# Will this change to a Trainium2 kernel pass its check?

The kernel runs 4 model parts in a row (moonenc, mixerb, ret350, qwenmoe) on the 8 cores of one Trainium2 chip. It is written with Tile and Bass and kept as a source tree under src/, which a build step joins into one file. The check builds it, runs it in the instruction-level simulator with the race detector on, and compares the outputs with a reference. The source before the change passes.

## The change

~~~diff
--- a/src/common/exchange.py
+++ b/src/common/exchange.py
@@ -8,12 +8,14 @@
     return tc.collective(replica_groups=GROUPS, shared_outs=landing, sems=len(LANES))
 def gather(k, lane, out, src, pattern, sizes=None):
     sem = k.cc.sems[LANES.index(lane)]
+    k.sources[lane] = src
     inc = k.cc.remote_dma_broadcast_einops(out, src, remote_sem=sem, repeat=pattern, sizes=sizes)
-    k.landed[lane] = k.cc.wait_inc(sem, inc, acquire=[out])
+    k.cc.wait_inc(sem, inc, acquire=[out])
 def scatter(k, lane, out, src, pattern, sizes=None):
     sem = k.cc.sems[LANES.index(lane)]
+    k.sources[lane] = src
     inc = k.cc.remote_dma_broadcast_einops(out, src, remote_sem=sem, rearrange=pattern, sizes=sizes)
-    k.landed[lane] = k.cc.wait_inc(sem, inc, acquire=[out])
+    k.cc.wait_inc(sem, inc, acquire=[out])
 def route(arm, r):
     peer = get_cc_xor_peer_info(arm.logical, (arm.logical ^ r) % CORES, node_id_4=arm.node_id_4)
     return {"pid": peer.peer_pid, "routing_id": peer.peer_routing_id, "dma_engine_mask": peer.peer_dma_mask}
--- a/src/common/norm.py
+++ b/src/common/norm.py
@@ -32,7 +32,7 @@
     power(k, s, col[0:n, 1:2], col[0:n, 0:1])
     nc.vector.wait_ge(s.pool, pool + 1)
     nc.vector.tensor_scalar(diag, k.c["ident32"][0:n, 0:n], col[0:n, 1:2], None, op0=ALU.mult).then_inc(s.dve, 1)
-    warm.fill(k, 4, spare)
+    warm.fill(k, 3, spare)
     nc.tensor.wait_ge(s.dve, dve + 2)
     nc.tensor.matmul(ps[:, 0:n], k.c["ones32"][0:n, :], diag, start=True, stop=True).then_inc(s.pe, 1)
 
--- a/src/common/stream.py
+++ b/src/common/stream.py
@@ -1,11 +1,14 @@
-from concourse import mybir
 RING = 16
 def ring(tc):
     return [tc.alloc_semaphore(f"ring{i}") for i in range(RING)]
 def pieces(whole, src, n=1):
     w = whole.shape[1] // n
     return [(whole, whole[:, w * i : w * i + w], src[:, w * i : w * i + w]) for i in range(n)]
-def issue(k, engine, loads, after=None):
+def issue(k, engine, loads, go=None, sent=None):
+    if go:
+        engine.keepalive_nop([engine.lower_ap(k.sources[go])])
+    if sent:
+        engine.clobber_nop([engine.lower_ap(k.sources[sent])])
     at, first = 0, k.streamed
     k.streamed += len(loads)
     while at < len(loads):
@@ -13,11 +16,8 @@
         while n < len(loads) and loads[n][0] is loads[at][0]:
             n += 1
         done = {(k.ring[(first + i) % RING], 16): [loads[at][0]] for i in range(at, n)}
-        with k.tc.tile_critical(name=f"load{first + at}", done=done) as section:
+        with k.tc.tile_critical(name=f"load{first + at}", done=done):
             for i in range(at, n):
                 engine.dma_start(out=loads[i][1], in_=loads[i][2]).then_inc(k.ring[(first + i) % RING], 16)
-        if after is not None and at == 0:
-            sync = mybir.DependencyInfo(mybir.DependencyClass.Sync, mybir.DependencyReason.DATA)
-            k.tc.add_manual_dep(section, k.landed[after].ins.name, sync, reason="the exchange goes first")
         at = n
 
--- a/src/common/transposes.py
+++ b/src/common/transposes.py
@@ -1,8 +1,7 @@
-def blocks(nc, out, src, ident, width, strided=False):
-    rows, first, n = src.shape[0], src.start_partition(), src.shape[1] // width
+def blocks(nc, out, src, ident, width, starts=None):
+    rows, first = src.shape[0], src.start_partition()
     eye = ident[first : first + rows, first : first + rows]
-    by_block = src.rearrange("t (p b) -> t b p", b=n) if strided else src.rearrange("t (b p) -> t b p", b=n)
-    for i in range(n):
-        last = nc.tensor.transpose(out[:, i, :], by_block[:, i, :], eye)
+    for i, at in enumerate(starts or range(0, src.shape[1], width)):
+        last = nc.tensor.transpose(out[:, i, :], src[:, at : at + width], eye)
     return last
 
--- a/src/mixerb/channels.py
+++ b/src/mixerb/channels.py
@@ -11,7 +11,7 @@
     nc.vector.wait_ge(s.dve, 1)
     norm.moments(k, s, [x2[:, 0:384], x2[:, 384:768]], EPS, 1)
     norm.apply(k, s, x2, t["hm2"], 1)
-    warm.fill(k, 10, 2)
+    warm.fill(k, 6, 2)
     nc.tensor.wait_ge(s.dve, 6)
     for j in range(2):
         transposes.blocks(nc, flips[j], t["hm2"][:, 384 * j : 384 * j + 384], k.c["ident"], 128).then_inc(s.pe, 1)
--- a/src/moonenc/config.py
+++ b/src/moonenc/config.py
@@ -8,8 +8,10 @@
 EPS = 1e-05
 SCALE = 0.138675049
 OWN = 80
-KB = 104
+KB = 128
 NB = 4
+STARTS = (0, 128, 256, 288)
+USED = (slice(0, 128),) * 3 + (slice(96, 128),)
 FB = 13
 CHUNKS = 5
 SEGMENTS = [(0, 32, 128), (32, 32, 384), (64, 16, 0)]
--- a/src/moonenc/ffn.py
+++ b/src/moonenc/ffn.py
@@ -1,6 +1,6 @@
 from src.common.consts import pick
 from src.common.types import ACT, ALU
-from src.moonenc.config import FB, NB, OWN, WIDTH
+from src.moonenc.config import FB, NB, OWN, USED, WIDTH
 GROUPS = [(0, 5), (5, 9), (9, 13)]
 def emit(k, s, t, w, i, whole, to, done):
     nc, a = k.nc, k.arena
@@ -9,12 +9,12 @@
     for g, (lo, hi) in enumerate(GROUPS):
         ps = banks[g][:, 0 : (hi - lo) * OWN]
         by_block = ps.rearrange("p (m t) -> p m t", t=OWN)
-        nc.tensor.matmul(by_block, t["b_up"][:, i, :], pick(k.c, FB, lo, hi, OWN), start=True, stop=False, skip_group_check=True)
+        nc.tensor.matmul(by_block, t["b_up"][:, i, :], pick(k.c, 128, lo, hi, OWN), start=True, stop=False, skip_group_check=True)
         for m in range(lo, hi):
-            for b in range(NB):
-                lhs = w["w_up"][:, b, m * 128 : m * 128 + 128]
+            for b, rows in enumerate(USED):
+                lhs = w["w_up"][rows, b, m * 128 : m * 128 + 128]
                 cols = ps[:, (m - lo) * OWN : (m - lo) * OWN + OWN]
-                mm = nc.tensor.matmul(cols, lhs, t["hT"][:, b, 0:OWN], start=False, stop=b == NB - 1, skip_group_check=True)
+                mm = nc.tensor.matmul(cols, lhs, t["hT"][rows, b, 0:OWN], start=False, stop=b == NB - 1, skip_group_check=True)
         mm.then_inc(s.pe, 1)
         nc.scalar.wait_ge(s.pe, g + 1)
         nc.scalar.activation(t["hid"][:, lo:hi, 0:OWN], by_block, ACT.Gelu_apprx_tanh).then_inc(s.act, 1)
--- a/src/moonenc/load.py
+++ b/src/moonenc/load.py
@@ -1,21 +1,24 @@
 from concourse import bass
 from src.common import stream
 from src.common.types import ALU
-from src.moonenc.config import CHUNKS, KB, SEGMENTS
+from src.moonenc.config import CHUNKS, FB, KB, NB, SEGMENTS, USED, WIDTH
 def tokens(k, engines, pids, dst):
     for i, (at, n, first) in enumerate(SEGMENTS):
         src = k.ins["moonenc_x"][bass.ds(first + pids[i % 2] * n, n), :]
         engines[i % 2].dma_start(out=dst[at : at + n, :], in_=src)
 def weights(k, w, i):
     out = []
+    last, full = USED[NB - 1], KB * (NB - 1)
     for n in ("w_k", "w_q", "w_v", "w_o", "w_up"):
-        out += stream.pieces(w[n], k.ins["moonenc_" + n][i].rearrange("(p b) n -> p b n", p=KB), 2 if n == "w_up" else 1)
+        src = k.ins["moonenc_" + n][i]
+        out.append((w[n], w[n][:, 0 : NB - 1, :], src[0:full, :].rearrange("(b p) n -> p b n", p=KB)))
+        out.append((w[n], w[n][last, NB - 1, :], src[full:WIDTH, :]))
     return out + stream.pieces(w["w_down"], k.ins["moonenc_w_down"][i].rearrange("(b p) n -> p b n", p=128))
 def gains(k, engine, t):
     for j, n in enumerate(("moonenc_g_a", "moonenc_g_m")):
         engine.dma_start(out=t["gain_rows"][2 * j : 2 * j + 2, :], in_=k.ins[n][:, :])
 def biases(k, t):
-    k.nc.sync.dma_start(out=t["b_up"], in_=k.ins["moonenc_b_up"].rearrange("l (m p) -> m l p", p=128))
+    k.nc.sync.dma_start(out=t["b_up"][0:FB], in_=k.ins["moonenc_b_up"].rearrange("l (m p) -> m l p", p=128))
     k.nc.sync.dma_start(out=t["b_down"], in_=k.ins["moonenc_b_down"].rearrange("(o l) n -> o l n", o=1))
 def turns(k, engine, t):
     for n in ("cos", "sin"):
--- a/src/moonenc/normed.py
+++ b/src/moonenc/normed.py
@@ -1,13 +1,13 @@
 from src.common import norm, transposes, warm
 from src.common.types import ALU
-from src.moonenc.config import EPS, KB, NB, OWN
-def emit(k, s, t, x, gain, done, first=(0, 0, 0), fillers=13, rows=None):
+from src.moonenc.config import EPS, KB, NB, OWN, STARTS
+def emit(k, s, t, x, gain, done, first=(0, 0, 0), fillers=9, rows=None):
     nc, a, (pe, dve, pool) = k.nc, k.arena, first
     ps = a.bank16(0, 0)[0:KB, 0 : NB * OWN].rearrange("p (b t) -> p b t", t=OWN)
     norm.moments(k, s, [x], EPS, dve)
     if rows is not None:
         turned = a.bank16(0, 1)[0:KB, 0 : NB * 4].rearrange("p (b g) -> p b g", g=4)
-        transposes.blocks(nc, turned, rows, k.c["ident"], KB, strided=True).then_inc(s.pe, 1)
+        transposes.blocks(nc, turned, rows, k.c["ident"], KB, STARTS).then_inc(s.pe, 1)
         pe, dve = pe + 1, dve + 1
         nc.vector.wait_ge(s.pe, pe)
         nc.vector.tensor_copy(t["gain"].rearrange("p j l b -> p b (j l)"), turned).then_inc(s.dve, 1)
@@ -15,7 +15,7 @@
     norm.apply(k, s, x, t["h"], pool + 1)
     warm.fill(k, fillers, 2)
     nc.tensor.wait_ge(s.dve, dve + 4)
-    transposes.blocks(nc, ps, t["h"], k.c["ident"], KB, strided=True).then_inc(s.pe, 1)
+    transposes.blocks(nc, ps, t["h"], k.c["ident"], KB, STARTS).then_inc(s.pe, 1)
     nc.vector.wait_ge(s.pe, pe + 1)
     nc.vector.tensor_tensor(t["hT"][:, :, 0:OWN], ps, gain.unsqueeze(2).to_broadcast([KB, NB, OWN]), op=ALU.mult).then_inc(s.dve, 1)
     nc.tensor.wait_ge(s.dve, dve + 5)
--- a/src/moonenc/output.py
+++ b/src/moonenc/output.py
@@ -1,16 +1,16 @@
 from src.common import transposes
 from src.common.types import ALU
-from src.moonenc.config import KB, NB, OWN, WIDTH
+from src.moonenc.config import KB, NB, OWN, STARTS, USED, WIDTH
 def emit(k, s, t, w, done):
     nc, a = k.nc, k.arena
     flip = a.bank16(1, 1)[0:KB, 0 : NB * OWN].rearrange("p (b t) -> p b t", t=OWN)
     out = a.bank(1, 0)[:, 0:WIDTH]
-    transposes.blocks(nc, flip, w["mix_all"], k.c["ident"], KB, strided=True).then_inc(s.pe, 1)
+    transposes.blocks(nc, flip, w["mix_all"], k.c["ident"], KB, STARTS).then_inc(s.pe, 1)
     nc.vector.wait_ge(s.pe, 1)
     nc.vector.tensor_copy(t["hT"][:, :, 0:OWN], flip).then_inc(s.dve, 1)
     nc.tensor.wait_ge(s.dve, 1)
-    for b in range(NB):
-        mm = nc.tensor.matmul(out, t["hT"][:, b, :], w["w_o"][:, b, :], start=b == 0, stop=b == NB - 1)
+    for b, rows in enumerate(USED):
+        mm = nc.tensor.matmul(out, t["hT"][rows, b, :], w["w_o"][rows, b, :], start=b == 0, stop=b == NB - 1)
     mm.then_inc(s.pe, 1)
     nc.vector.wait_ge(s.pe, 2)
     nc.vector.tensor_tensor(t["x"], out[0:OWN], t["x"], op=ALU.add).then_inc(s.dve, 1)
--- a/src/moonenc/plan.py
+++ b/src/moonenc/plan.py
@@ -15,7 +15,7 @@
     ("turn_c", [128, CHUNKS, ROT], BF16),
     ("turn_s", [128, CHUNKS, ROT], BF16),
     ("gain", [KB, 2, 2, NB], BF16),
-    ("b_up", [FB, 2, 128], BF16),
+    ("b_up", [128, 2, 128], BF16),
     ("b_down", [1, 2, WIDTH], BF16),
 ]
 HAND = [
--- a/src/moonenc/qkv.py
+++ b/src/moonenc/qkv.py
@@ -1,11 +1,11 @@
-from src.moonenc.config import HEAD, NB, OWN, WIDTH
+from src.moonenc.config import HEAD, NB, OWN, USED, WIDTH
 def emit(k, s, t, w, done, first=(0, 0)):
     nc, a, (pe, dve) = k.nc, k.arena, first
     banks = {"w_k": a.bank(1, 0), "w_q": a.bank(1, 1), "w_v": a.bank(2, 0)}
     out = {n: t["qkv"][:, :, HEAD * i : HEAD * i + HEAD] for i, n in enumerate(("w_q", "w_k", "w_v"))}
     for n, ps in banks.items():
-        for b in range(NB):
-            mm = nc.tensor.matmul(ps[:, 0:WIDTH], t["hT"][:, b, :], w[n][:, b, :], start=b == 0, stop=b == NB - 1)
+        for b, rows in enumerate(USED):
+            mm = nc.tensor.matmul(ps[:, 0:WIDTH], t["hT"][rows, b, :], w[n][rows, b, :], start=b == 0, stop=b == NB - 1)
         mm.then_inc(s.pe, 1)
     nc.vector.wait_ge(s.pe, pe + 1)
     nc.vector.tensor_copy(out["w_k"], by_head(banks["w_k"])).then_inc(s.dve, 1)
--- a/src/moonenc/run.py
+++ b/src/moonenc/run.py
@@ -3,7 +3,7 @@
 from src.moonenc.config import BLOCK, CHUNKS, HEAD
 def start(k, t, w):
     k.nc.vector.memset(t["hT"], 0.0)
-    k.nc.vector.memset(t["hid"], 0.0)
+    k.nc.vector.memset(t["b_up"], 0.0)
     k.nc.vector.memset(t["qkv"][:, :, 3 * HEAD : BLOCK], 1.0)
     with ticks.section(k, "encoder_start") as done:
         normed.emit(k, k.ticks[0], t, t["x16"], t["gain"][:, 0, 0, :], done, fillers=2, rows=t["gain_rows"])
@@ -11,6 +11,7 @@
     send_heads(k, t, w, 0)
     k.nc.vector.memset(t["qT"], 0.0)
     k.nc.vector.memset(t["kT"], 0.0)
+    k.nc.gpsimd.memset(t["hid"], 0.0)
     k.nc.vector.tensor_copy(t["x"], t["x16"])
 def send_heads(k, t, w, i):
     how = "R (j i) (S e) -> S (R i) j e"
--- a/src/moonenc/turn.py
+++ b/src/moonenc/turn.py
@@ -16,7 +16,7 @@
         nc.vector.tensor_tensor(t2[:, :, :, :, i], pairs[:, :, :, :, 1 - i], sn, op=ALU.mult).then_inc(s.dve, 1)
     nc.vector.wait_ge(s.dve, 3)
     nc.vector.tensor_tensor(t["qk"][:, :, :, 0:ROT], t["t1"], t["t2"], op=ALU.add).then_inc(s.dve, 1)
-    warm.fill(k, 6, 3)
+    warm.fill(k, 4, 3)
     nc.tensor.wait_ge(s.dve, 4)
     nc.tensor.wait_ge(s.act, 1)
     for j in (1, 0):
--- a/src/ret350/ffn.py
+++ b/src/ret350/ffn.py
@@ -27,7 +27,7 @@
             nc.scalar.activation(t["sq"][:, at], x2[i], ACT.Square).then_inc(s.act, 1)
             at = slice(4 - 4 * i, 8 - 4 * i)
             nc.vector.tensor_tensor(t["xg"][:, at], x2[1 - i], gain[:, at].unsqueeze(2).to_broadcast([128, 4, OWN]), op=ALU.mult).then_inc(s.dve, 1)
-        warm.fill(k, 5, 1)
+        warm.fill(k, 3, 1)
         nc.tensor.wait_ge(s.act, 2)
         norm.columns(k, s, ps, [t["sq"][:, b, :] for b in range(RB)], t["col"], 1 / WIDTH, EPS_RMS, 1, 2, 0, 1)
         nc.vector.wait_ge(s.pe, 3)
@@ -35,7 +35,7 @@
             at = slice(4 * j, 4 * j + 4)
             each = ps[:, 0:OWN].unsqueeze(1).to_broadcast([128, 4, OWN])
             nc.vector.tensor_tensor(t["hrT"][:, at], t["xg"][:, at], each, op=ALU.mult).then_inc(s.dve, 1)
-        warm.fill(k, 3, 1)
+        warm.fill(k, 2, 1)
         nc.tensor.wait_ge(s.dve, 6)
         for g in range(2):
             ps = a.bank(1, g)
--- a/src/ret350/load.py
+++ b/src/ret350/load.py
@@ -11,7 +11,7 @@
     out = []
     for n in names:
         src = k.ins["ret350_" + n].rearrange("(b p) n -> p b n", p=128)
-        out += stream.pieces(t["r" + n], src, {"w_up": 2, "w_down": 4}.get(n, 1))
+        out += stream.pieces(t["r" + n], src, {"w_up": 4, "w_down": 4}.get(n, 1))
     return out
 def turns(k, t):
     nc, a, half = k.nc, k.arena, k.half
--- a/src/ret350/mix.py
+++ b/src/ret350/mix.py
@@ -27,7 +27,7 @@
     norm.power(k, s, by_u[:, 3, :], by_u[:, 2, :])
     for u in range(2):
         ps = a.bank16(0, u)[:, 0:512].rearrange("p (j q) -> p j q", q=128)
-        warm.fill(k, 5 - 4 * u, 1)
+        warm.fill(k, 4 - 3 * u, 1)
         nc.tensor.wait_ge(s.dve, 3 * u + 3)
         transposes.blocks(nc, ps, t["m"][:, u, :], k.c["ident"], 128).then_inc(s.pe, 1)
         nc.vector.wait_ge(s.pe, 3 + u)
--- a/src/ret350/rows.py
+++ b/src/ret350/rows.py
@@ -9,7 +9,7 @@
     nc.vector.wait_ge(y.act, 1)
     nc.vector.tensor_tensor(sq, x, x, op=ALU.mult).then_inc(s.dve, 1)
     nc.vector.tensor_tensor(xg, x, t["rg_a"].unsqueeze(2).to_broadcast([128, NB, OWN]), op=ALU.mult).then_inc(s.dve, 1)
-    warm.fill(k, 6, 2)
+    warm.fill(k, 3, 2)
     nc.tensor.wait_ge(s.dve, dve + 1)
     squares = [sq[:, b % NB, :] for b in range(RB)]
     norm.columns(k, s, ps, squares, t["col"], 1 / WIDTH, EPS_RMS, pe, dve + 2, pool, 2)
--- a/src/schedule.py
+++ b/src/schedule.py
@@ -21,7 +21,7 @@
         self.arena = arena.Arena(self.nc)
         self.c = self.arena.pack(arena.CONST, arena.SMALL_MOONENC, consts.plan())
         self.warm = tc.alloc_semaphore("warm")
-        self.landed, self.credits = {}, {}
+        self.sources, self.credits = {}, {}
         self.streamed = 0
         self.rows_of_columns = self.arena.pack(arena.LAND - 512, arena.LAND, columns.plan_rows())["col_rows"]
         self.ticks, self.ring = ticks.alloc(tc), stream.ring(tc)
@@ -43,7 +43,7 @@
         tables.load(k, ACT.Exp)
         moonenc_load.tokens(k, (nc.sync, nc.scalar), (k.pid, at_act), me["x16"])
         moonenc_load.gains(k, nc.scalar, me)
-        stream.issue(k, nc.sync, l0[0:3])
+        stream.issue(k, nc.sync, l0[0:6])
         moonenc_load.turns(k, nc.scalar, me)
         ret350_load.decay(k, nc.scalar, rt)
         k.half = nc.vector.partition_id() % 2
@@ -54,42 +54,43 @@
         moonenc.start(k, me, layers[0])
         moonenc_load.tables(k, me)
         ret350_load.gaps(k, rt)
-        warm.run(k, 10, 3)
-        stream.issue(k, nc.sync, l0[3:], after="qkv0")
+        warm.run(k, 7, 3)
         moonenc_load.biases(k, me)
+        stream.issue(k, nc.sync, l0[6:], go="qkv0")
         columns.load(k, nc.sync, k.rows_of_columns)
         columns.load_own(k, nc.sync, k.rows_of_columns, k.ins["mixerb_b_td0"], own)
         ret350_load.small(k, rt)
         moonenc.heads_out(k, me, layers[0], 0)
         ret350_load.fade(k, rt, (0, 1, 2))
         tables.load(k, ACT.Gelu_apprx_tanh)
-        warm.run(k, 12, 3)
-        stream.issue(k, nc.sync, l1, after="heads0")
+        warm.run(k, 6, 3)
+        stream.issue(k, nc.sync, l1, go="heads0")
         mixerb_load.small(k, mx)
         qwenmoe_load.small(k, qw)
+        stream.issue(k, nc.sync, lm[0:4])
         moonenc.layer_to_layer(k, me, *layers)
         tables.load(k, ACT.Exp)
         ret350_load.fade(k, rt, (3,))
         columns.turn(k, k.rows_of_columns)
-        warm.run(k, 12, 3)
-        stream.issue(k, nc.sync, lm[0:6], after="qkv1")
+        warm.run(k, 9, 3)
+        stream.issue(k, nc.sync, lm[4:8], go="qkv1")
         moonenc.heads_out(k, me, layers[1], 1)
         tables.load(k, ACT.Gelu_apprx_tanh)
         ret350_load.turns(k, rt)
-        warm.run(k, 10, 3)
-        stream.issue(k, nc.sync, lm[6:11], after="heads1")
+        warm.run(k, 6, 3)
+        stream.issue(k, nc.sync, lm[8:13], go="heads1")
         with ticks.section(k, "encoder_mixer") as done:
             moonenc.rest(k, me, layers[1], 1, mx["xm"], mx["xm"][:, 0:416], done)
             mixerb_rows.emit(k, k.ticks[0], mx, done, first=2)
         mixerb.send_rows(k, mx)
         ret350_load.pick_rows(k, rt)
         mixerb.prepare(k, mx)
-        stream.issue(k, nc.sync, lm[11:12], after="rows")
-        warm.run(k, 33, 3)
+        stream.issue(k, nc.sync, lm[13:14], go="rows")
+        warm.run(k, 12, 3)
         mixerb.channels_out(k, mx)
-        stream.issue(k, nc.sync, lm[12:] + lr[0:5], after="chans")
+        stream.issue(k, nc.sync, lr[0:6], go="chans")
         qwenmoe_load.tables(k, qw)
-        warm.run(k, 18, 3)
+        warm.run(k, 10, 3)
         with ticks.section(k, "mixer_ret") as done:
             mixerb.up(k, mx, done)
             ret350_load.fold_rows(k, k.ticks[3], rt, ("w_k", "w_q"), done)
@@ -98,12 +99,12 @@
             mixerb.flip(k, mx, done)
         ret350.send_rows(k, rt)
         ret350.fold_late(k, rt)
-        warm.run(k, 20, 3)
-        stream.issue(k, nc.sync, lr[5:9], after="hr")
-        stream.issue(k, nc.sync, qwenmoe_load.weight(k, qw, "w_k", "raw"))
+        warm.run(k, 14, 3)
+        stream.issue(k, nc.sync, lr[6:12], sent="hr")
         ret350.retain(k, rt)
-        warm.run(k, 17, 0)
-        stream.issue(k, nc.sync, lr[9:], after="po1")
+        warm.run(k, 12, 0)
+        stream.issue(k, nc.sync, qwenmoe_load.weight(k, qw, "w_k", "raw"), sent="po1")
+        stream.issue(k, nc.sync, lr[12:])
         stream.issue(k, nc.sync, qwenmoe_load.weight(k, qw, "w_q", "raw_q"))
         stream.issue(k, nc.sync, qwenmoe_load.weight(k, qw, "w_v", "raw_v"))
         ret350.up(k, rt, mx["y1T"])
@@ -117,14 +118,14 @@
             qwenmoe.rows_out(k, qw, rt["y2T"], done)
             ret350.flip(k, rt, done)
         qwenmoe.send_rows(k, qw)
-        stream.issue(k, nc.sync, qwenmoe_load.weight(k, qw, "w_o", "qw_o"), after="n")
-        warm.run(k, 20, 3)
+        stream.issue(k, nc.sync, qwenmoe_load.weight(k, qw, "w_o", "qw_o"), sent="n")
+        warm.run(k, 14, 3)
         qwenmoe_load.fold_q(k, k.ticks[0], qw)
         exchange.store(k, [y0, y1])
         qwenmoe.residual_out(k, qw, rt["y2"])
         exchange.give_credit(k, "credit", k.rows[0])
         qwenmoe.attend(k, qw)
-        warm.run(k, 11, 2)
+        warm.run(k, 18, 2)
         y2 = exchange.rows_to_rank0(k, "y2", 0, rt["y2"], k.outs[2], ret350_config.SEGMENTS)
         exchange.to_rank0(k, [y2], credit="credit")
         exchange.store(k, [y2])
~~~

## Review

The diff drops FB from the shape of the tile b_up, changes KB to 128 and blocks to STARTS 0, 128, 256, 288. This look starts from the hunk of src/moonenc/plan.py: which tiles carry KB, NB and FB shapes, and where in the arena do they lie?

~~~text
$ cat -n src/moonenc/plan.py | sed -n '1,70p'
1	from src.common import arena
2	from src.common.types import BF16, F32
3	from src.moonenc.config import BLOCK, CHUNKS, FB, FF, HEAD, HEADS, KB, NB, OWN, ROT, TOKENS, WIDTH
4	WEIGHTS = [
5	    ("w_q", [KB, NB, WIDTH], BF16),
6	    ("w_k", [KB, NB, WIDTH], BF16),
7	    ("w_v", [KB, NB, WIDTH], BF16),
8	    ("w_o", [KB, NB, WIDTH], BF16),
9	    ("w_up", [KB, NB, FF], BF16),
10	    ("w_down", [128, FB, WIDTH], BF16),
11	]
12	SMALL = [
13	    ("cos", [128, CHUNKS, ROT // 2], BF16),
14	    ("sin", [128, CHUNKS, ROT // 2], BF16),
15	    ("turn_c", [128, CHUNKS, ROT], BF16),
16	    ("turn_s", [128, CHUNKS, ROT], BF16),
17	    ("gain", [KB, 2, 2, NB], BF16),
18	    ("b_up", [FB, 2, 128], BF16),
19	    ("b_down", [1, 2, WIDTH], BF16),
20	]
21	HAND = [
22	    ("x", [OWN, WIDTH], F32),
23	]
24	WORK = [
25	    ("x16", [OWN, WIDTH], BF16),
26	    ("h", [OWN, WIDTH], BF16),
27	    ("hT", [KB, NB, 128], BF16),
28	    ("qkv", [OWN, HEADS, BLOCK], BF16),
29	    ("t1", [128, CHUNKS, 2, ROT], F32),
30	    ("t2", [128, CHUNKS, 2, ROT], F32),
31	    ("qk", [128, CHUNKS, 2, HEAD], BF16),
32	    ("qT", [128, TOKENS], BF16),
33	    ("kT", [128, TOKENS], BF16),
34	    ("nmax", [128, 8], F32),
35	    ("diag", [128, TOKENS], BF16),
36	    ("pT", [128, CHUNKS, TOKENS], BF16),
37	    ("rsum", [128, 8], F32),
38	    ("mix", [128, CHUNKS, HEAD], BF16),
39	    ("hid", [128, FB, 128], BF16),
40	]
41	LAND = [
42	    ("qkv_all", [128, CHUNKS, BLOCK], BF16),
43	    ("mix_all", [OWN, HEADS * HEAD], BF16),
44	]
45	def place(a):
46	    t = a.pack(arena.SMALL_MOONENC, arena.SMALL_MIXERB, SMALL)
47	    t |= a.pack(arena.HAND, arena.WORK, HAND)
48	    t |= a.pack(arena.WORK, arena.SPARE, WORK)
49	    t["gain_rows"] = a.put("gain_rows", [4, WIDTH], BF16, arena.SPARE + 3072)
50	    layers = []
51	    for i, slot in enumerate((arena.SLOT_A, arena.SLOT_B)):
52	        w = a.pack(slot, slot + 37440, [(f"{n}{i}", s, d) for n, s, d in WEIGHTS])
53	        land = a.pack(arena.LAND + i * 2432, arena.LAND_MIXERB, [(f"{n}{i}", s, d) for n, s, d in LAND])
54	        layers.append({n[:-1]: ap for n, ap in (w | land).items()})
55	    return t, layers
~~~

The tiles w_q to w_up, gain and hT are sized by KB and NB, b_up stands in SMALL, and gain_rows is placed apart at SPARE plus 3072. From the load.py hunk: how do biases, gains, turns and weights write these tiles, and which other writes of moonenc tiles stand near them?

~~~text
$ cat -n src/moonenc/load.py | sed -n '1,50p'
1	from concourse import bass
2	from src.common import stream
3	from src.common.types import ALU
4	from src.moonenc.config import CHUNKS, KB, SEGMENTS
5	def tokens(k, engines, pids, dst):
6	    for i, (at, n, first) in enumerate(SEGMENTS):
7	        src = k.ins["moonenc_x"][bass.ds(first + pids[i % 2] * n, n), :]
8	        engines[i % 2].dma_start(out=dst[at : at + n, :], in_=src)
9	def weights(k, w, i):
10	    out = []
11	    for n in ("w_k", "w_q", "w_v", "w_o", "w_up"):
12	        out += stream.pieces(w[n], k.ins["moonenc_" + n][i].rearrange("(p b) n -> p b n", p=KB), 2 if n == "w_up" else 1)
13	    return out + stream.pieces(w["w_down"], k.ins["moonenc_w_down"][i].rearrange("(b p) n -> p b n", p=128))
14	def gains(k, engine, t):
15	    for j, n in enumerate(("moonenc_g_a", "moonenc_g_m")):
16	        engine.dma_start(out=t["gain_rows"][2 * j : 2 * j + 2, :], in_=k.ins[n][:, :])
17	def biases(k, t):
18	    k.nc.sync.dma_start(out=t["b_up"], in_=k.ins["moonenc_b_up"].rearrange("l (m p) -> m l p", p=128))
19	    k.nc.sync.dma_start(out=t["b_down"], in_=k.ins["moonenc_b_down"].rearrange("(o l) n -> o l n", o=1))
20	def turns(k, engine, t):
21	    for n in ("cos", "sin"):
22	        for c in range(CHUNKS):
23	            at, rows, first = SEGMENTS[c // 2]
24	            src = k.ins["moonenc_" + n][first : first + 8 * rows, :].rearrange("(r t) n -> r t n", t=rows)
25	            engine.dma_start(out=t[n][:, c, :], in_=src[:, 16 * c - at : 16 * c - at + 16, :])
26	def tables(k, t):
27	    nc = k.nc
28	    c2 = t["turn_c"].rearrange("p c (n two) -> p c n two", two=2)
29	    s2 = t["turn_s"].rearrange("p c (n two) -> p c n two", two=2)
30	    for j in range(2):
31	        nc.vector.tensor_copy(c2[:, :, :, j], t["cos"])
32	    nc.vector.tensor_scalar(s2[:, :, :, 0], t["sin"], -1.0, None, op0=ALU.mult)
33	    nc.vector.tensor_copy(s2[:, :, :, 1], t["sin"])
~~~

The layout in plan.py showed where the tiles are packed but no order of access. From the schedule.py hunks: where does each load with go or sent stand against the section, send and read of its source, and what else runs on nc.sync between them?

~~~text
$ cat -n src/schedule.py | sed -n '14,93p'
14	from src.ret350 import config as ret350_config
15	from src.ret350 import load as ret350_load
16	from src.ret350 import plan as ret350_plan
17	from src.ret350 import run as ret350
18	class Kernel:
19	    def __init__(self, tc, ins, outs):
20	        self.tc, self.nc, self.ins, self.outs = tc, tc.nc, ins, outs
21	        self.arena = arena.Arena(self.nc)
22	        self.c = self.arena.pack(arena.CONST, arena.SMALL_MOONENC, consts.plan())
23	        self.warm = tc.alloc_semaphore("warm")
24	        self.landed, self.credits = {}, {}
25	        self.streamed = 0
26	        self.rows_of_columns = self.arena.pack(arena.LAND - 512, arena.LAND, columns.plan_rows())["col_rows"]
27	        self.ticks, self.ring = ticks.alloc(tc), stream.ring(tc)
28	        self.rows = exchange.ring_of_rows(self.nc)
29	        self.res = self.nc.dram_tensor("res", [8, 32, 1024], BF16)[:, :, :]
30	def run(tc, ins, outs):
31	    k = Kernel(tc, ins, outs)
32	    me, layers = moonenc_plan.place(k.arena)
33	    mx, rt, qw = mixerb_plan.place(k.arena), ret350_plan.place(k.arena), qwenmoe_plan.place(k.arena)
34	    landing = [w[n] for w in layers for n in ("qkv_all", "mix_all")] + [mx["h_all"], mx["z_all"], rt["hr_all"], rt["po0_all"], rt["po1_all"]]
35	    landing += [qw["n_all"], qw["mix0_all"], qw["mix1_all"], qw["y3_0_all"], qw["y3_1_all"], k.res, *k.rows]
36	    with tc.manual_schedule(), exchange.enter(tc, landing) as k.cc:
37	        nc, own = k.nc, moonenc_config.SEGMENTS
38	        l0, l1 = (moonenc_load.weights(k, w, i) for i, w in enumerate(layers))
39	        lm = mixerb_load.weights(k, mx)
40	        lr = ret350_load.weights(k, rt, ("w_k", "w_q", "w_v", "w_g", "w_o", "w_up", "w_down"))
41	        nc.vector.memset(k.c["first"], 0.0)
42	        k.pid, at_act = nc.sync.partition_id(), nc.scalar.partition_id()
43	        tables.load(k, ACT.Exp)
44	        moonenc_load.tokens(k, (nc.sync, nc.scalar), (k.pid, at_act), me["x16"])
45	        moonenc_load.gains(k, nc.scalar, me)
46	        stream.issue(k, nc.sync, l0[0:3])
47	        moonenc_load.turns(k, nc.scalar, me)
48	        ret350_load.decay(k, nc.scalar, rt)
49	        k.half = nc.vector.partition_id() % 2
50	        consts.build(nc, k.c)
51	        ret350_load.iotas(k, rt)
52	        consts.build_late(nc, k.c)
53	        warm.run(k, 7, 3)
54	        moonenc.start(k, me, layers[0])
55	        moonenc_load.tables(k, me)
56	        ret350_load.gaps(k, rt)
57	        warm.run(k, 10, 3)
58	        stream.issue(k, nc.sync, l0[3:], after="qkv0")
59	        moonenc_load.biases(k, me)
60	        columns.load(k, nc.sync, k.rows_of_columns)
61	        columns.load_own(k, nc.sync, k.rows_of_columns, k.ins["mixerb_b_td0"], own)
62	        ret350_load.small(k, rt)
63	        moonenc.heads_out(k, me, layers[0], 0)
64	        ret350_load.fade(k, rt, (0, 1, 2))
65	        tables.load(k, ACT.Gelu_apprx_tanh)
66	        warm.run(k, 12, 3)
67	        stream.issue(k, nc.sync, l1, after="heads0")
68	        mixerb_load.small(k, mx)
69	        qwenmoe_load.small(k, qw)
70	        moonenc.layer_to_layer(k, me, *layers)
71	        tables.load(k, ACT.Exp)
72	        ret350_load.fade(k, rt, (3,))
73	        columns.turn(k, k.rows_of_columns)
74	        warm.run(k, 12, 3)
75	        stream.issue(k, nc.sync, lm[0:6], after="qkv1")
76	        moonenc.heads_out(k, me, layers[1], 1)
77	        tables.load(k, ACT.Gelu_apprx_tanh)
78	        ret350_load.turns(k, rt)
79	        warm.run(k, 10, 3)
80	        stream.issue(k, nc.sync, lm[6:11], after="heads1")
81	        with ticks.section(k, "encoder_mixer") as done:
82	            moonenc.rest(k, me, layers[1], 1, mx["xm"], mx["xm"][:, 0:416], done)
83	            mixerb_rows.emit(k, k.ticks[0], mx, done, first=2)
84	        mixerb.send_rows(k, mx)
85	        ret350_load.pick_rows(k, rt)
86	        mixerb.prepare(k, mx)
87	        stream.issue(k, nc.sync, lm[11:12], after="rows")
88	        warm.run(k, 33, 3)
89	        mixerb.channels_out(k, mx)
90	        stream.issue(k, nc.sync, lm[12:] + lr[0:5], after="chans")
91	        qwenmoe_load.tables(k, qw)
92	        warm.run(k, 18, 3)
93	        with ticks.section(k, "mixer_ret") as done:
~~~

The layout in plan.py did not show who else writes the tiles that pick reads. The diff widens moonenc's use of pick from FB to 128 partitions and selects rows of each block by USED: where are pick, b_up, strided and the exchange calls defined and used over src?

~~~text
$ grep -rnE 'def pick|pick\(|SMALL_MOONENC|b_up|strided|landed|exchange\.(gather|scatter)|after=|transposes\.blocks' src
src/qwenmoe/run.py:6:    exchange.gather(k, "n", t["n_all"], t["nT"].rearrange("p b t -> p (b t)"), "R p f -> S p R f")
src/qwenmoe/run.py:8:    exchange.gather(k, "res", k.res, y2[32:64, :], "R p f -> S R p f")
src/qwenmoe/run.py:15:        exchange.gather(k, f"mix{h}", t[f"mix{h}_all"], t[f"mix{h}"], "R p f -> S p R f")
src/qwenmoe/attention.py:58:    transposes.blocks(nc, flips[i], p(t, i), k.c["ident"], 128).then_inc(s.pe, 1)
src/mixerb/channels.py:17:        transposes.blocks(nc, flips[j], t["hm2"][:, 384 * j : 384 * j + 384], k.c["ident"], 128).then_inc(s.pe, 1)
src/mixerb/channels.py:40:        nc.tensor.matmul(by_block, t["b_c0up"], pick(k.c, FB, lo, hi, OWN), start=True, stop=False, skip_group_check=True)
src/mixerb/run.py:6:    exchange.scatter(k, "rows", t["h_all"], t["hm"], "R p (S c) -> S p R c")
src/mixerb/run.py:9:    exchange.scatter(k, "chans", t["z_all"], t["z"], "R p (S c) -> S p R c")
src/schedule.py:22:        self.c = self.arena.pack(arena.CONST, arena.SMALL_MOONENC, consts.plan())
src/schedule.py:24:        self.landed, self.credits = {}, {}
src/schedule.py:58:        stream.issue(k, nc.sync, l0[3:], after="qkv0")
src/schedule.py:67:        stream.issue(k, nc.sync, l1, after="heads0")
src/schedule.py:75:        stream.issue(k, nc.sync, lm[0:6], after="qkv1")
src/schedule.py:80:        stream.issue(k, nc.sync, lm[6:11], after="heads1")
src/schedule.py:87:        stream.issue(k, nc.sync, lm[11:12], after="rows")
src/schedule.py:90:        stream.issue(k, nc.sync, lm[12:] + lr[0:5], after="chans")
src/schedule.py:102:        stream.issue(k, nc.sync, lr[5:9], after="hr")
src/schedule.py:106:        stream.issue(k, nc.sync, lr[9:], after="po1")
src/schedule.py:120:        stream.issue(k, nc.sync, qwenmoe_load.weight(k, qw, "w_o", "qw_o"), after="n")
src/ret350/mix.py:32:        transposes.blocks(nc, ps, t["m"][:, u, :], k.c["ident"], 128).then_inc(s.pe, 1)
src/ret350/run.py:7:    exchange.gather(k, "hr", t["hr_all"], t["hrT"][:, 0:NB].rearrange("p b t -> p (b t)"), "R p f -> S p R f")
src/ret350/run.py:16:        exchange.scatter(k, f"po{u}", t[f"po{u}_all"], t[f"po{u}"], "R (S i) f -> S (R i) f", sizes={"i": 16})
src/ret350/load.py:53:def pick_rows(k, t):
src/common/arena.py:5:SMALL_MOONENC, SMALL_MIXERB, SMALL_RET350, SMALL_QWENMOE = 5632, 8832, 14208, 14720
src/common/stream.py:8:def issue(k, engine, loads, after=None):
src/common/stream.py:21:            k.tc.add_manual_dep(section, k.landed[after].ins.name, sync, reason="the exchange goes first")
src/common/consts.py:26:def pick(c, rows, lo, hi, width):
src/common/transposes.py:1:def blocks(nc, out, src, ident, width, strided=False):
src/common/transposes.py:4:    by_block = src.rearrange("t (p b) -> t b p", b=n) if strided else src.rearrange("t (b p) -> t b p", b=n)
src/common/columns.py:30:    transposes.blocks(nc, ps[:, 0:n].unsqueeze(1), rows[0:n, :], k.c["ident"], 128)
src/common/columns.py:33:    transposes.blocks(nc, ps[0:OWN, 0:1].unsqueeze(1), rows[OWN_ROW : OWN_ROW + 1, 0:OWN], k.c["ident"], OWN)
src/common/exchange.py:12:    k.landed[lane] = k.cc.wait_inc(sem, inc, acquire=[out])
src/common/exchange.py:16:    k.landed[lane] = k.cc.wait_inc(sem, inc, acquire=[out])
src/common/exchange.py:23:    landed = sum(16 if r < 4 else 8 for r in range(CORES))
src/common/exchange.py:31:            k.cc.wait_inc(k.cc.sems[LANES.index(lane)], landed, acquire=[buf(None)])
src/moonenc/output.py:8:    transposes.blocks(nc, flip, w["mix_all"], k.c["ident"], KB, strided=True).then_inc(s.pe, 1)
src/moonenc/plan.py:18:    ("b_up", [FB, 2, 128], BF16),
src/moonenc/plan.py:46:    t = a.pack(arena.SMALL_MOONENC, arena.SMALL_MIXERB, SMALL)
src/moonenc/run.py:17:    exchange.scatter(k, f"qkv{i}", w["qkv_all"], t["qkv"].rearrange("p h e -> p (h e)"), how, sizes={"i": 16})
src/moonenc/run.py:23:    exchange.scatter(k, f"heads{i}", w["mix_all"], t["mix"].rearrange("p c e -> p (c e)"), how, sizes={"i": 16, "j": CHUNKS})
(45 lines in all)
~~~

The listing of moonenc/load.py showed that biases writes b_up; the last lines showed that pick is defined at consts.py line 26 and that lm is sliced by position. The diff moves lm[0:4] before layer_to_layer: where do all slots lie in the arena, where are the large weights placed, and how many pieces has each list?

~~~text
$ grep -rnE 'SLOT_|SPARE|arena\.[A-Z_0-9]+|pieces\(|^[A-Z_0-9, ]+ = [0-9(]|^    \("w_|def (pack|put)' src
src/qwenmoe/config.py:1:TOKENS = 256
src/qwenmoe/config.py:2:WIDTH = 2048
src/qwenmoe/config.py:3:HALF_WIDTH = 1024
src/qwenmoe/config.py:4:OWN = 32
src/qwenmoe/config.py:5:HEADS = 2
src/qwenmoe/config.py:6:HEAD = 128
src/qwenmoe/config.py:7:ROT = 64
src/qwenmoe/config.py:8:COLS = 256
src/qwenmoe/config.py:9:NB = 8
src/qwenmoe/config.py:10:EPS = 1e-06
src/qwenmoe/config.py:11:SCALE = 0.088388348
src/qwenmoe/config.py:13:_ALL = ("core_a", "core_b", "hbm")
src/qwenmoe/plan.py:44:    t = a.pack(arena.SMALL_QWENMOE, arena.HAND, SMALL)
src/qwenmoe/plan.py:45:    tail = arena.SLOT_C + 32768
src/qwenmoe/plan.py:46:    t |= a.pack(tail, arena.SLAB, [("raw", [128, *RAW], BF16), ("wf_k", [128, NB, COLS], BF16)])
src/qwenmoe/plan.py:47:    t |= a.pack(arena.WORK + 10240, arena.WORK + 12288, [("ftmp", [128, 2, COLS], F32)])
src/qwenmoe/plan.py:48:    t |= a.pack(arena.SLOT_A + 32768, arena.SLOT_B, [("wf_q", [128, NB, COLS], BF16)])
src/qwenmoe/plan.py:50:    t |= a.pack(arena.SLOT_B, arena.SLOT_B + 24576, on)
src/qwenmoe/plan.py:51:    t |= a.pack(arena.LAND - 5120, arena.LAND, [("vtmp", [128, 2, 2, COLS], F32)])
src/qwenmoe/plan.py:52:    t |= a.pack(arena.WORK, arena.LAND - 5120, WORK)
src/qwenmoe/plan.py:53:    t |= a.pack(arena.LAND, arena.TABLES_RET350, LAND)
src/qwenmoe/attention.py:4:P_READY = (6, 8, 11, 15)
src/qwenmoe/attention.py:5:FLIPPED = (5, 6, 7, 9)
src/qwenmoe/attention.py:6:MIXED = (8, 10)
src/qwenmoe/load.py:10:    return stream.pieces(t[dst], k.ins["qwenmoe_" + n].rearrange("(b p) n -> p b n", p=128))
src/mixerb/config.py:1:TOKENS = 640
src/mixerb/config.py:2:WIDTH = 768
src/mixerb/config.py:3:FIRST = 416
src/mixerb/config.py:4:OWN = 80
src/mixerb/config.py:5:CH = 96
src/mixerb/config.py:6:TF = 384
src/mixerb/config.py:7:TB = 3
src/mixerb/config.py:8:FF = 3072
src/mixerb/config.py:9:FB = 24
src/mixerb/config.py:10:NB = 6
src/mixerb/config.py:11:EPS = 1e-06
src/mixerb/plan.py:12:    ("w_tu0", [OWN, 8, TF], BF16),
src/mixerb/plan.py:13:    ("w_td0", [128, TB, 8, OWN], BF16),
src/mixerb/plan.py:14:    ("w_c0up", [128, NB, FF], BF16),
src/mixerb/plan.py:33:    t = a.pack(arena.SMALL_MIXERB, arena.SMALL_RET350, SMALL)
(133 lines in all)
~~~

The moonenc plan showed weights at SLOT_A and SLOT_B with a limit of 37440 bytes. The diff slices lm anew, so this look asks for the mixerb load list: which tiles does it fill, in which order, and how many entries does it return?

~~~text
$ cat -n src/mixerb/load.py | sed -n '1,50p'
1	from src.common import stream
2	from src.mixerb.config import OWN, WIDTH
3	from src.moonenc.config import SEGMENTS
4	def small(k, t):
5	    nc, ins = k.nc, k.ins
6	    for n in ("g_t0", "b_t0"):
7	        row = ins["mixerb_" + n].rearrange("(o n) -> o n", o=1)
8	        nc.sync.dma_start(out=t[n], in_=row.to_broadcast([OWN, WIDTH]))
9	    nc.sync.dma_start(out=t["b_tu0"], in_=ins["mixerb_b_tu0"].rearrange("(m p) -> m p", p=128))
10	    nc.sync.dma_start(out=t["b_c0up"], in_=ins["mixerb_b_c0up"].rearrange("(m p) -> m p", p=128))
11	    nc.sync.dma_start(out=t["b_c0down"], in_=ins["mixerb_b_c0down"].rearrange("(o n) -> o n", o=1))
12	def weights(k, t):
13	    ins, out = k.ins, []
14	    for at, n, first in SEGMENTS:
15	        rows = ins["mixerb_w_tu0"][first : first + 8 * n, :].rearrange("(r t) f -> t r f", t=n)
16	        out.append((t["w_tu0"], t["w_tu0"][at : at + n], rows))
17	    out.append((t["td_raw"], t["td_raw"], ins["mixerb_w_td0"].rearrange("(b p) n -> p b n", p=128)))
18	    up, down = (ins["mixerb_w_" + n].rearrange("(b p) n -> p b n", p=128) for n in ("c0up", "c0down"))
19	    out += stream.pieces(t["w_c0up"], up, 6) + stream.pieces(t["w_c0down"], down, 4)
20	    return out
21	def owner_order(k, t):
22	    for at, n, first in SEGMENTS:
23	        src = t["td_raw"][:, :, first : first + 8 * n].rearrange("p b (r t) -> p b r t", t=n)
24	        k.nc.gpsimd.tensor_copy(t["w_td0"][:, :, :, at : at + n], src)
~~~

The moonenc plan did not show where mixerb weights lie. The piece list of lm decides which bytes lm[0:4] may overwrite: at which slots and offsets does the mixerb plan put them?

~~~text
$ cat -n src/mixerb/plan.py | sed -n '1,75p'
1	from src.common import arena
2	from src.common.types import BF16, F32
3	from src.mixerb.config import CH, FB, FF, NB, OWN, TB, TF, WIDTH
4	SMALL = [
5	    ("g_t0", [OWN, WIDTH], BF16),
6	    ("b_t0", [OWN, WIDTH], BF16),
7	    ("b_tu0", [TB, 128], BF16),
8	    ("b_c0up", [FB, 128], BF16),
9	    ("b_c0down", [1, WIDTH], BF16),
10	]
11	WEIGHTS = [
12	    ("w_tu0", [OWN, 8, TF], BF16),
13	    ("w_td0", [128, TB, 8, OWN], BF16),
14	    ("w_c0up", [128, NB, FF], BF16),
15	]
16	WORK = [
17	    ("part", [OWN, WIDTH], F32),
18	    ("hm", [OWN, WIDTH], BF16),
19	    ("u", [128, TB, CH], BF16),
20	    ("z", [OWN, WIDTH], BF16),
21	    ("x2", [OWN, WIDTH], F32),
22	    ("hm2", [OWN, WIDTH], BF16),
23	    ("x2a", [OWN, WIDTH], BF16),
24	    ("x2b", [OWN, WIDTH], BF16),
25	    ("hmT", [128, NB, OWN], BF16),
26	    ("mhid", [128, 4, FB // 4, OWN], BF16),
27	]
28	LAND = [
29	    ("h_all", [OWN, 8, CH], BF16),
30	    ("z_all", [OWN, 8, CH], BF16),
31	]
32	def place(a):
33	    t = a.pack(arena.SMALL_MIXERB, arena.SMALL_RET350, SMALL)
34	    t |= a.pack(arena.HAND, arena.HAND + 1664, [("y1T", [128, NB, OWN], BF16)])
35	    t |= a.pack(arena.HAND + 1664, arena.WORK, [("xm", [OWN, WIDTH], BF16), ("y1", [OWN, WIDTH], BF16)])
36	    t |= a.pack(arena.SLOT_C, arena.SLAB, WEIGHTS)
37	    t |= a.pack(arena.SPARE + 5632, arena.LAND, [("td_raw", [128, TB, 8 * OWN], BF16)])
38	    t |= a.pack(arena.SLOT_A, arena.SLOT_B, [("w_c0down", [128, FB, WIDTH], BF16)])
39	    t |= a.pack(arena.WORK, arena.LAND, WORK)
40	    t |= a.pack(arena.LAND_MIXERB, arena.TABLES_RET350, LAND)
41	    return t
~~~

mixerb/load.py gives lm 3 + 1 + 6 + 4 = 14 entries, so the new slices 0:4, 4:8, 8:13, 13:14 cover it; lm[0:4] fills w_tu0 in SLOT_C and td_raw at SPARE plus 5632. The wide grep cut off before common/arena.py: what are the arena bounds and how does pack place tiles?

~~~text
$ cat -n src/common/arena.py | sed -n '1,60p'
1	import math
2	from src.common.types import BF16, BYTES, F32
3	SLAB = 207 * 1024
4	CONST = 0
5	SMALL_MOONENC, SMALL_MIXERB, SMALL_RET350, SMALL_QWENMOE = 5632, 8832, 14208, 14720
6	HAND = 20096
7	WORK = 27392
8	SPARE = WORK + 23040
9	LAND = 60416
10	LAND_MIXERB = LAND + 18944
11	TABLES_RET350 = LAND + 22016
12	SLOT_A = 90240
13	SLOT_B = SLOT_A + 37440
14	SLOT_C = SLOT_B + 37440
15	class Arena:
16	    def __init__(self, nc):
17	        self.nc = nc
18	        self.base = -(-nc.sbuf_base // 64) * 64
19	        nc.alloc_sbuf_tensor("slab", [128, (SLAB + 64) // 2], BF16)
20	        self.pairs = [nc.alloc_psum_tensor(f"pair{i}", [128, 1024], F32) for i in range(4)]
21	    def put(self, name, shape, dtype, offset):
22	        assert offset % 32 == 0, (name, offset)
23	        assert offset + math.prod(shape[1:]) * BYTES[dtype] <= SLAB, (name, offset)
24	        flat = self.nc.alloc_sbuf_tensor_at(
25	            name, [shape[0], math.prod(shape[1:])], dtype, offset=self.base + offset
26	        )
27	        return flat[:] if len(shape) == 2 else split(flat[:], shape[1:])
28	    def pack(self, base, limit, rows):
29	        out, at = {}, base
30	        for name, shape, dtype in rows:
31	            out[name] = self.put(name, shape, dtype, at)
32	            at += -(-math.prod(shape[1:]) * BYTES[dtype] // 32) * 32
33	        assert at <= limit, (base, at, limit)
34	        return out
35	    def bank(self, pair, half=None):
36	        t = self.pairs[pair]
37	        return split(t[:], [2, 512]) if half is None else t[:, half * 512 : half * 512 + 512]
38	    def bank16(self, pair, half):
39	        return self.bank(pair, half).bitcast(BF16)
40	def split(ap, dims):
41	    names = "abcdef"[: len(dims)]
42	    sizes = dict(zip(names, dims))
43	    return ap.rearrange(f"p ({' '.join(names)}) -> p {' '.join(names)}", **sizes)
~~~

The mixerb plan puts w_c0down in SLOT_A and w_tu0, w_td0 and w_c0up in SLOT_C. The diff sends a first w_up piece of lr before the section mixer_ret: where do the ret350 weights and work tiles lie against those three?

~~~text
$ cat -n src/ret350/plan.py | sed -n '1,75p'
1	from src.common import arena
2	from src.common.types import BF16, F32, I32
3	from src.ret350.config import FB, FF, HALF, NB, OWN, Q, QK, RB, TOKENS, V, WIDTH
4	SMALL = [
5	    ("rg_a", [128, NB], BF16),
6	    ("ld16", [1, 1], BF16),
7	    ("ld", [128, 1], F32),
8	    ("off0", [128, 2, 4], I32),
9	    ("off1", [128, 8], F32),
10	    ("off", [128, 4], F32),
11	    ("sel", [128, 2, OWN], BF16),
12	]
13	SCRATCH = [
14	    ("gap0", [128, Q], I32),
15	    ("gap1", [128, Q], F32),
16	    ("gap2", [128, Q], F32),
17	    ("trig", [128, 2, 4, HALF], BF16),
18	]
19	TABLES = [
20	    ("cos_k", [HALF, TOKENS], BF16),
21	    ("sin_k", [HALF, TOKENS], BF16),
22	    ("cos_q", [HALF, Q], BF16),
23	    ("sin_q", [HALF, Q], BF16),
24	    ("fade", [128, 4, Q], F32),
25	]
26	WEIGHTS = [
27	    ("rw_q", [128, RB, QK], BF16),
28	    ("rw_k", [128, RB, QK], BF16),
29	    ("rw_v", [128, RB, V], BF16),
30	    ("rw_g", [128, RB, V], BF16),
31	    ("rw_o", [128, 4, WIDTH], BF16),
32	]
33	ROWS = [
34	    ("hk", [128, NB, TOKENS], BF16),
35	    ("hq", [128, NB, Q], BF16),
36	]
37	WORK = [
38	    ("vv", [128, 4, V], BF16),
39	    ("th", [128, 2, V], F32),
40	    ("sg", [128, 2, V], BF16),
41	    ("rp", [128, 4, Q], BF16),
42	    ("hrT", [128, RB, OWN], BF16),
43	    ("q2", [128, 2, Q], BF16),
44	    ("k2", [128, 2, TOKENS], BF16),
45	]
46	NORM = [
47	    ("sq", [128, RB, OWN], BF16),
48	    ("xg", [128, RB, OWN], F32),
49	    ("col", [OWN, 2 + OWN], F32),
50	]
51	TURN = [
52	    ("ta", [128, TOKENS], F32),
53	    ("tb", [128, TOKENS], F32),
54	]
55	LATE = [
56	    ("m", [128, 2, V], BF16),
57	    ("mT", [128, 4, Q], BF16),
58	    ("po0", [128, WIDTH], BF16),
59	    ("po1", [128, WIDTH], BF16),
60	    ("rhid", [128, FB, OWN], BF16),
61	]
62	LAND = [
63	    ("hr_all", [128, 8, NB * OWN], BF16),
64	    ("po0_all", [128, WIDTH], BF16),
65	    ("po1_all", [128, WIDTH], BF16),
66	]
67	def place(a):
68	    t = a.pack(arena.SMALL_RET350, arena.SMALL_QWENMOE, SMALL)
69	    t |= a.pack(arena.HAND + 5248, arena.WORK, [("y2", [OWN, WIDTH], BF16)])
70	    t |= a.pack(arena.SPARE, arena.SPARE + 5632, SCRATCH)
71	    t["gap3"] = a.put("gap3", [128, Q], F32, arena.SPARE)
72	    t |= a.pack(arena.TABLES_RET350, arena.SLOT_A, TABLES)
73	    t |= a.pack(arena.SLOT_B, arena.SLOT_C, WEIGHTS)
74	    t |= a.pack(arena.SLOT_C, arena.SLAB, [("rw_up", [128, RB, FF], BF16)])
75	    t |= a.pack(arena.SLOT_A, arena.SLOT_B, [("rw_down", [128, FB, WIDTH], BF16)])
~~~

rw_up starts at SLOT_C, where w_tu0, w_td0 and w_c0up lie; td_raw ends at 59904, which is LAND minus 512, above the limit of moonenc WORK (50432). The diff also adds two nops and matmuls on partitions 96 to 127: what do the libraries say of keepalive_nop, clobber_nop and a matmul's start partition?

~~~text
$ grep -rnE 'def (keepalive_nop|clobber_nop)|(base|start)_partition.*(32|64|96)|(32|64|96).*(base|start)_partition|[Bb]ase partition.*(32|64|96)|(keepalive|clobber)_nop' lib/concourse
(library or docs, not printed)
~~~

The grep gave stubs at bass_primitives_rust.pyi 177 to 182, a use at tile.py 898, and no limit on matmul start partitions. A larger hazard: with six loads first and eleven per layer, lm[0] is load 22 and shares ring semaphore 6 with load 6, w_o of layer 0. How does tile.py treat done on a reused semaphore?

~~~text
$ grep -rnE 'tile_critical|\bdone\b|done_|_done' lib/concourse/tile.py
(library or docs, not printed)
~~~

Those lines did not show how done is handled; the section is likely defined in a stub. What do the libraries say of done, and is a second increment of the same semaphore ordered behind the first load's completion?

~~~text
$ grep -rnE 'def tile_critical|done=|``done|`done`|semaphore.*(reuse|earlier section|previous section)|(two|both|another|other) sections?' lib/concourse
(library or docs, not printed)
~~~

The grep pointed to tile_rust.pyi lines 673 and 849 and did not show how done treats a reused semaphore. Ring reuse of load 22 on semaphore 6 therefore stays open. Offsets and the list slices were worked through from printed lines. Does the changed kernel pass the check?

## Verdict

1. KB becomes 128 and blocks start at 0, 128, 256, 288. USED takes rows 96 to 127 of the last block, columns 384 to 415, so no column counts twice, and the unloaded weight rows are not used by the changed matmuls. Whether a matmul may start at partition 96 is open; a grep found no limit.
2. b_up grows to 128 partitions. start clears it before biases (load.py 17-19) fills 13 rows, so the rest is zero. pack (arena.py 28-34) advances by bytes per partition, so no offset moves. The body of pick was not read.
3. lm has 3 + 1 + 6 + 4 = 14 entries and the new slices cover it. lm[0:4] fills w_tu0 in SLOT_C and td_raw at 56064 to 59904, above the limit of moonenc WORK (50432) and up to LAND - 512, so it spares layer 0.
4. The early rw_up piece covers a quarter of rw_up from SLOT_C. raw at SLOT_C + 32768 bounds it at likely 8192 bytes, under w_c0up at 9984. The last readers of w_tu0 and w_td0 were not read.
5. The go and sent nops replace the manual dependencies. Their semantics are open.
6. The greatest risk: load 22 (lm[0]) shares ring semaphore 6 with load 6 (w_o, layer 0), whose reader comes later in program order. Both are issued on nc.sync; likely Tile orders them. Open, weighed as likely harmless.

Forecast: passes.

## The check

~~~text
tile_stack_moonenc_mixerb_ret350_qwenmoe.py: 47 modules, 1754 lines
Relative error of output 0 in the simulator: 4.233e-03
Relative error of output 1 in the simulator: 5.065e-03
Relative error of output 2 in the simulator: 7.367e-03
Relative error of output 3 in the simulator: 8.112e-03
1 passed
~~~

## What the pass rests on

The changed kernel passed, which answers the question but not why. The ffn.py hunk multiplies all 128 partitions of b_up by pick(k.c, 128, ...), and biases fills 13. Does pick give a full 128 rows, so that rows 13 to 127 of b_up are really read?

~~~text
$ cat -n src/common/consts.py | sed -n '1,45p'
1	from src.common import columns
2	from src.common.types import ALU, BF16, F32
3	def plan():
4	    return [
5	        ("ident", [128, 128], BF16),
6	        ("ones", [128, 128], BF16),
7	        ("zeros", [128, 128], BF16),
8	        ("minus_half", [128, 8], F32),
9	        ("ones32", [64, 128], F32),
10	        ("ident32", [128, 128], F32),
11	        ("stats", [128, 24], F32),
12	        ("mv", [128, 8], F32),
13	        ("first", [128, 2], F32),
14	        *columns.plan(),
15	    ]
16	def build(nc, c):
17	    nc.gpsimd.memset(c["zeros"], 0.0)
18	    nc.gpsimd.memset(c["ones"], 1.0)
19	    nc.gpsimd.memset(c["minus_half"], -0.5)
20	    nc.gpsimd.affine_select(
21	        c["ident"], c["ones"], pattern=[[-1, 128]], compare_op=ALU.is_equal, fill=0.0, base=0, channel_multiplier=1
22	    )
23	def build_late(nc, c):
24	    nc.vector.tensor_copy(c["ident32"], c["ident"])
25	    nc.vector.memset(c["ones32"], 1.0)
26	def pick(c, rows, lo, hi, width):
27	    return c["ident"][0:rows, lo:hi].unsqueeze(2).to_broadcast([rows, hi - lo, width])
~~~

The layout and loads gave just two writers of b_up, biases and a clearing in moonenc/run.py from the diff. Where does the memset stand in start, and does another line in that file clear or fill the tile?

~~~text
$ cat -n src/moonenc/run.py | sed -n '1,50p'
1	from src.common import exchange, ticks
2	from src.moonenc import attention, ffn, normed, output, qkv, turn
3	from src.moonenc.config import BLOCK, CHUNKS, HEAD
4	def start(k, t, w):
5	    k.nc.vector.memset(t["hT"], 0.0)
6	    k.nc.vector.memset(t["b_up"], 0.0)
7	    k.nc.vector.memset(t["qkv"][:, :, 3 * HEAD : BLOCK], 1.0)
8	    with ticks.section(k, "encoder_start") as done:
9	        normed.emit(k, k.ticks[0], t, t["x16"], t["gain"][:, 0, 0, :], done, fillers=2, rows=t["gain_rows"])
10	        qkv.emit(k, k.ticks[1], t, w, done)
11	    send_heads(k, t, w, 0)
12	    k.nc.vector.memset(t["qT"], 0.0)
13	    k.nc.vector.memset(t["kT"], 0.0)
14	    k.nc.gpsimd.memset(t["hid"], 0.0)
15	    k.nc.vector.tensor_copy(t["x"], t["x16"])
16	def send_heads(k, t, w, i):
17	    how = "R (j i) (S e) -> S (R i) j e"
18	    exchange.scatter(k, f"qkv{i}", w["qkv_all"], t["qkv"].rearrange("p h e -> p (h e)"), how, sizes={"i": 16})
19	def heads_out(k, t, w, i):
20	    with ticks.section(k, "head") as done:
21	        turn.emit(k, k.ticks[0], t, w, done)
22	        attention.emit(k, k.ticks[2], k.ticks[0], t, w, done)
23	    how = "R (S i) (j e) -> S (j i) (R e)"
24	    exchange.scatter(k, f"heads{i}", w["mix_all"], t["mix"].rearrange("p c e -> p (c e)"), how, sizes={"i": 16, "j": CHUNKS})
25	def rest(k, t, w, i, whole, to, done):
26	    output.emit(k, k.ticks[0], t, w, done)
27	    normed.emit(k, k.ticks[1], t, t["x"], t["gain"][:, 1, i, :], done)
28	    ffn.emit(k, k.ticks[2], t, w, i, whole, to, done)
29	def layer_to_layer(k, t, w, w_next):
30	    with ticks.section(k, "encoder") as done:
31	        rest(k, t, w, 0, t["x"], t["x"], done)
32	        normed.emit(k, k.ticks[0], t, t["x"], t["gain"][:, 0, 1, :], done, first=(2, 2, 0))
33	        qkv.emit(k, k.ticks[1], t, w_next, done, first=(1, 5))
34	    send_heads(k, t, w_next, 1)
~~~

pick returns ident with all 128 rows, so the bias matmul reads 128 partitions of b_up, and line 6 is the one line of moonenc/run.py that clears it. Does the run reject the read of rows 13 to 127 once that memset is gone?

The memset of b_up at src/moonenc/run.py line 6 fills partitions 13 to 127, which biases never loads, since its DMA writes b_up[0:FB] with FB = 13. The bias matmul in src/moonenc/ffn.py contracts over 128 partitions with pick(k.c, 128, lo, hi, OWN). ident gives weight 0 to rows 13 and above, but they are still read. Without the memset the matmul should read unwritten SBUF: the check of bytes read should report uninitialized memory for b_up at the first ffn of the encoder.

~~~diff
--- a/src/moonenc/run.py
+++ b/src/moonenc/run.py
@@ -3,7 +3,6 @@
 from src.moonenc.config import BLOCK, CHUNKS, HEAD
 def start(k, t, w):
     k.nc.vector.memset(t["hT"], 0.0)
-    k.nc.vector.memset(t["b_up"], 0.0)
     k.nc.vector.memset(t["qkv"][:, :, 3 * HEAD : BLOCK], 1.0)
     with ticks.section(k, "encoder_start") as done:
         normed.emit(k, k.ticks[0], t, t["x16"], t["gain"][:, 0, 0, :], done, fillers=2, rows=t["gain_rows"])
~~~

A bad read: the simulator stops in the encoder's first ffn, at the bias matmul in src/moonenc/ffn.py, naming b_up and uninitialized bytes in the partitions from 13 up. The build succeeds.

~~~text
tile_stack_moonenc_mixerb_ret350_qwenmoe.py: 47 modules, 1753 lines
E   concourse.bass_interp.WorkerFailure: Worker process crashed during simulation: 1 (exit code 1), 2 (exit code 1), 3 (exit code 1), 6 (exit code 1)
E   Worker 1 raised RuntimeError: Attempt to read data for sbuf tensor timed_kernel/b_up_110 (id: 23) accessed memory that's partially uninitialized [len(self.mem_ids) = 171]
E   caused by RuntimeError: in instruction I-707: OpDebugInfo(OpDebugInfoData { op_name: None, tensorizer_id: None, filename: Some("tile_stack_moonenc_mixerb_ret350_qwenmoe.py"), lineno: Some(686), bass_funcname: Some("moonenc_ffn__emit"), kernel_name: Some("test_tile_stack_moonenc_mixerb_ret350_qwenmoe:timed_kernel"), 
E   (The other workers' errors are in this exception's `raised`, and on stderr.)
1 failed
~~~

## Why

The changed kernel passed. In src/moonenc/ffn.py the bias matmul now contracts over 128 partitions of b_up, while biases in src/moonenc/load.py loads 13, b_up[0:FB]. The memset at line 6 of src/moonenc/run.py clears the whole tile before that load. With the memset removed, worker 1 stopped in moonenc_ffn__emit with b_up "partially uninitialized", although pick gives rows 13 and above weight 0. The runs do not isolate the shared ring semaphores, the go and sent nops, the early piece of rw_up, or the matmuls on partitions 96 to 127, so why these hold stays open. In these runs, reading b_up on rows that neither a load nor a memset had written failed; reading just the FB loaded rows, as before the change, or all 128 after the memset held.

Read before the verdict: src/moonenc/plan.py:1-70, src/moonenc/load.py:1-50, src/schedule.py:14-93, src/mixerb/load.py:1-50, src/mixerb/plan.py:1-75, src/common/arena.py:1-60, src/ret350/plan.py:1-75.
